# Will this change to a Trainium2 kernel pass its check?

The kernel runs 3 model parts in a row (swinl, vae, smol135) on the 8 cores of one Trainium2 chip. It is written with Tile and Bass and kept as a source tree under src/, which a build step joins into one file. The check builds it, runs it in the instruction-level simulator with the race detector on, and compares the outputs with a reference. The source before the change passes.

## The change

~~~diff
--- a/src/common/norms.py
+++ b/src/common/norms.py
@@ -10,11 +10,13 @@
     return st.dve(V.bn_aggr(out=mv, in_=stats.rearrange("p c s -> p (c s)")))
 def deviation(S, sd, var, eps):
     return S.activation(out=sd, in_=var, func=SQRT, bias=eps)
-def group_scale(m, bank, every, there, gain, bias):
+def group_scale(m, bank, every, there, gain, bias, fill=None):
     st, v, V = m.st, m.v, m.nc.vector
     ps = m.bank[bank][:, 0:64]
     st.wait("pe", there, m.stream.event(GROUP))
     e = st.pe(m.nc.tensor.matmul(ps, lhsT=m.c.group16, rhs=every[:].rearrange("p r c -> p (r c)"), start=True, stop=True))
+    if fill:
+        fill()
     st.wait("dve", e)
     e = st.dve(V.tensor_reduce(out=v.mom[:], in_=ps.rearrange("p (r c) -> p c r", r=8), axis=X, op=ALU.add))
     mean, square = (v.mom[:].rearrange("p (k c) -> p k c", c=2)[:, :, c] for c in range(2))
--- a/src/swinl/back.py
+++ b/src/swinl/back.py
@@ -21,9 +21,10 @@
     h2t, high = ln2.first(m, there, late, i)
     pipes.warm(m, 7, 5)
     low = mlp.run(m, h2t, high, later)
-    m.nc.scalar.preload_act_table_set("sqrt_and_others")
+    m.up1 = mlp.later_up(m, 0, 8)
     m.stat, read = out.stats(m, low)
     m.x2 = out.save(m, read)
+    m.nc.scalar.preload_act_table_set("sqrt_and_others")
     st.wait("pool", m.stat)
     for send in exchange.sends(m):
         send.to_all(m.v.st1[:, send.r, :], s.sum[:], m.got["st1"])
@@ -34,5 +35,4 @@
     m.sent1 = exchange.over(m)
     plan.landed(m, "dve", plan.GROUP)
     consts.rope(m)
-    m.up1 = mlp.later_up(m, 0, 8)
 
--- a/src/swinl/mlp.py
+++ b/src/swinl/mlp.py
@@ -65,7 +65,7 @@
     return m.st.pe(i)
 def later_up(m, a, b, *there):
     s, st = m.s, m.st
-    st.wait("pe", m.h2tb, m.x2, *there)
+    st.wait("pe", m.h2tb, *there)
     for u in range(a, b):
         i = up(m, u, m.bank[LATER[u // 8]][:, 64 * (u % 8) : 64 * (u % 8) + 64], s.h2tb, start=u % 8 == 0)
     return st.pe(i)
--- a/src/vae/first.py
+++ b/src/vae/first.py
@@ -17,7 +17,7 @@
         P.matmul(spots[o], lhsT=v.ct[0:2, 128 * o : 128 * o + 128], rhs=m.c.ones[0:2, 0 : XS - 1], start=o % 2 == 0, stop=False, skip_group_check=True)
     scale = norms.group_scale(m, NORM, v.st1, (m.got["st1"], 16), "vae_g_r1", "vae_b_r1")
     S.preload_act_table_set("silu_and_others")
-    m.up2 = mlp.later_up(m, 8, 16)
+    m.up2 = mlp.later_up(m, 8, 16, m.x2)
     there = gn.activate(m, v.s1, lambda k: v.xs[:, :, k], WIDE, 2, scale, (m.got["tail"], 2), m.x2)
     done = pipes.conv(m, spots, v.wc1, v.s1, [(e, w) for e, w in zip(there, m.loads["c1"])])
     S.preload_act_table_set("sqrt_and_others")
@@ -31,6 +31,6 @@
         send.finish()
     m.sent2 = exchange.over(m)
     m.folded = fold.run(m, (2, 3))
-    m.up3 = mlp.later_up(m, 16, 24)
+    pipes.warm(m, 7, 6)
     return spots
 
--- a/src/vae/normed.py
+++ b/src/vae/normed.py
@@ -1,9 +1,13 @@
-from src.common import exchange, norms
+from src.common import exchange, norms, pipes
 from src.common.api import ALU, IDENT
+from src.swinl import mlp
 from src.vae.config import ALL, N, NORM, TILES
 def run(m):
     v, st, V, S = m.v, m.st, m.nc.vector, m.nc.scalar
-    scale = norms.group_scale(m, NORM, v.st3, (m.got["st3"], 16), "vae_g_at", "vae_b_at")
+    def fill():
+        m.up3 = mlp.later_up(m, 16, 24)
+        pipes.warm(m, 0, 8)
+    scale = norms.group_scale(m, NORM, v.st3, (m.got["st3"], 16), "vae_g_at", "vae_b_at", fill)
     st.wait("dve", scale, m.xin)
     st.wait("act", scale, m.xin)
     out = []
~~~

## Review

The change moves the later_up calls for units 0-7 and 16-23 and drops the m.x2 wait from both. What do the bank choices and waits in src/swinl/mlp.py say?

~~~text
$ cat -n src/swinl/mlp.py | sed -n '1,80p'
1	from src.common.api import ALU, GELU
2	from src.common.consts import column
3	from src.swinl import ln2, oproj, plan
4	from src.swinl.config import HIDDEN
5	RING = (4, 5, 0, 1)
6	LATER = (5, 6, 7)
7	def split(m, batch, x1, *there):
8	    s, st, V, out = m.s, m.st, m.nc.vector, []
9	    for (ps, cols), e in zip(oproj.spots(m, batch), there):
10	        n = ps.shape[0]
11	        st.wait("dve", e)
12	        st.wait("dve", st.dve(V.tensor_copy(x1[:n, 0, cols], ps)))
13	        out.append(st.dve(V.tensor_tensor(out=x1[:n, 1, cols], in0=ps, in1=x1[:n, 0, cols], op=ALU.subtract)))
14	    return out
15	def up(m, u, ps, src, start=True):
16	    for k in range(6):
17	        i = m.nc.tensor.matmul(ps, lhsT=m.s.wup[u // 6][:, k, 128 * (u % 6) : 128 * (u % 6) + 128], rhs=src[:, k, :], start=start and k == 0, stop=k == 5, skip_group_check=True)
18	    return i
19	def down(m, u, spots, hid, first):
20	    for k, out in enumerate(spots):
21	        f = first + k
22	        i = m.nc.tensor.matmul(out, lhsT=m.s.wdn[u // 6][:, u % 6, 128 * f : 128 * f + 128], rhs=hid[:, u, :], start=u == 0 and k == 0, stop=u == HIDDEN - 1, skip_group_check=True)
23	    return i
24	def residual(m, spots, x1, first):
25	    P, n = m.nc.tensor, spots[0].shape[1]
26	    plan.landed(m, "pe", plan.BD)
27	    for k, out in enumerate(spots):
28	        cols = slice(128 * (first + k), 128 * (first + k) + 128)
29	        for part in range(2):
30	            P.matmul(out, lhsT=x1[:n, part, cols], rhs=m.c.eye[:n, :n], start=False, stop=False, skip_group_check=True)
31	        P.matmul(out, lhsT=m.s.bd[0:1, cols], rhs=m.c.ones[0:1, 0:n], start=False, stop=False, skip_group_check=True)
32	def gelu(m, u, ps, hid):
33	    return m.st.act(m.nc.scalar.activation(out=hid[:, u, :], in_=ps, func=GELU, bias=column(m, "swinl_b_up", u)))
34	def run(m, h2t, high, later):
35	    s, st = m.s, m.st
36	    tiles = [m.bank[6][:, 100 * k : 100 * k + 100] for k in range(4)]
37	    x1 = split(m, 0, s.x1, high, high)
38	    h2b = ln2.later(m, later)
39	    x1b = split(m, 1, s.x1b, h2b, h2b)
40	    done = []
41	    for u in range(HIDDEN):
42	        st.wait("pe", *(h2t if u == 0 else x1[u - 2 : u - 1] if u in (2, 3) else done[u - 4 : u - 3] if u >= 4 else ()), *m.loads["up", u // 6])
43	        ps = m.bank[RING[u % 4]][:, 0:100]
44	        st.wait("act", st.pe(up(m, u, ps, s.h2t)))
45	        done.append(gelu(m, u, ps, s.hid))
46	        if u == 18:
47	            m.h2tb = ln2.turn(m, h2b, x1b[1])
48	        if u >= 2:
49	            st.wait("pe", done[u - 2], *m.loads["down", (u - 2) // 6])
50	            down(m, u - 2, tiles, s.hid, 0)
51	            if u == 8:
52	                st.wait("pe", *x1)
53	                residual(m, tiles, s.x1, 0)
54	    for u in (HIDDEN - 2, HIDDEN - 1):
55	        st.wait("pe", done[u])
56	        i = down(m, u, tiles, s.hid, 0)
57	    return st.pe(i)
58	def rest(m, bank):
59	    s, tiles = m.s, [m.bank[bank][:, 100 * k : 100 * k + 100] for k in range(2)]
60	    m.st.wait("pe", *m.loads["rest"])
61	    for u in range(HIDDEN):
62	        i = down(m, u, tiles, s.hid, 4)
63	        if u == 1:
64	            residual(m, tiles, s.x1, 4)
65	    return m.st.pe(i)
66	def later_up(m, a, b, *there):
67	    s, st = m.s, m.st
68	    st.wait("pe", m.h2tb, m.x2, *there)
69	    for u in range(a, b):
70	        i = up(m, u, m.bank[LATER[u // 8]][:, 64 * (u % 8) : 64 * (u % 8) + 64], s.h2tb, start=u % 8 == 0)
71	    return st.pe(i)
72	def later_gelu(m, banks):
73	    m.nc.scalar.preload_act_table_set("gelu_apprx_tanh_and_others")
74	    out = []
75	    for u in range(HIDDEN):
76	        m.st.wait("act", banks[u // 8])
77	        out.append(gelu(m, u, m.bank[LATER[u // 8]][:, 64 * (u % 8) : 64 * (u % 8) + 64], m.s.hidb))
78	    return out
79	def later_down(m, hidden, a, b):
80	    s, st = m.s, m.st
~~~

Hazards named: first block into bank 5 without m.x2 beside the ring (4, 5, 0, 1) and out.stats; third block into bank 7 later; warm(7, 6) and warm(0, 8) over live banks; activation-table order. These need the consumers of the moved events. Where in src/ do m.up1, m.up2, m.up3, m.x2, m.h2tb, m.stat and the table preloads occur?

~~~text
$ grep -rnE 'up[123]\b|m\.x2|h2tb|m\.stat\b|preload_act|later_up|later_gelu|later_down|mlp\.rest' src
src/swinl/ln2.py:35:    S.preload_act_table_set("gelu_apprx_tanh_and_others")
src/swinl/ln2.py:57:        i = V.tensor_scalar(out=s.h2tb[:, f, :], in0=spot(f), scalar1=column(m, "swinl_g_m", f), scalar2=column(m, "swinl_b_m", f), op0=ALU.mult, op1=ALU.add)
src/swinl/mlp.py:47:            m.h2tb = ln2.turn(m, h2b, x1b[1])
src/swinl/mlp.py:66:def later_up(m, a, b, *there):
src/swinl/mlp.py:68:    st.wait("pe", m.h2tb, m.x2, *there)
src/swinl/mlp.py:70:        i = up(m, u, m.bank[LATER[u // 8]][:, 64 * (u % 8) : 64 * (u % 8) + 64], s.h2tb, start=u % 8 == 0)
src/swinl/mlp.py:72:def later_gelu(m, banks):
src/swinl/mlp.py:73:    m.nc.scalar.preload_act_table_set("gelu_apprx_tanh_and_others")
src/swinl/mlp.py:79:def later_down(m, hidden, a, b):
src/swinl/front.py:47:    nc.scalar.preload_act_table_set("natural_log_exp_and_others")
src/swinl/front.py:53:    nc.scalar.preload_act_table_set("sqrt_and_others")
src/swinl/back.py:24:    m.nc.scalar.preload_act_table_set("sqrt_and_others")
src/swinl/back.py:25:    m.stat, read = out.stats(m, low)
src/swinl/back.py:26:    m.x2 = out.save(m, read)
src/swinl/back.py:27:    st.wait("pool", m.stat)
src/swinl/back.py:30:        st.wait("pool", m.x2)
src/swinl/back.py:37:    m.up1 = mlp.later_up(m, 0, 8)
src/vae/first.py:19:    S.preload_act_table_set("silu_and_others")
src/vae/first.py:20:    m.up2 = mlp.later_up(m, 8, 16)
src/vae/first.py:21:    there = gn.activate(m, v.s1, lambda k: v.xs[:, :, k], WIDE, 2, scale, (m.got["tail"], 2), m.x2)
src/vae/first.py:23:    S.preload_act_table_set("sqrt_and_others")
src/vae/first.py:34:    m.up3 = mlp.later_up(m, 16, 24)
src/vae/queries.py:15:    hidden = mlp.later_gelu(m, (m.up1, m.up2, m.up3))
src/vae/fold.py:4:    st.wait("pe", m.h2tb, *m.loads["k"])
src/vae/attend.py:15:    mlp.later_down(m, hidden, 0, HIDDEN // 2)
src/vae/attend.py:16:    S.preload_act_table_set("exp_and_others")
src/vae/attend.py:38:    later = mlp.later_down(m, hidden, HIDDEN // 2, HIDDEN)
src/vae/second.py:17:    S.preload_act_table_set("silu_and_others")
src/vae/second.py:20:    S.preload_act_table_set("sqrt_and_others")
src/vae/second.py:37:    m.x2r = out.save_rest(m, 0, mlp.rest(m, 0))
src/vae/second.py:38:    m.yo = out.rows(m, 1, m.s.yo, out.tiles(m), m.x2, m.x2r)
src/common/arena.py:29:    ("s_xo", B, 768), ("s_xob", B, 768), ("s_bo", B, 768), ("s_bd", B, 768), ("s_h2", B, 768), ("s_h2b", B, 768), ("s_h2t", B, 6, 100), ("s_h2tb", B, 6, 64),
src/common/consts.py:58:    nc.scalar.preload_act_table_set("sqrt_and_others")
src/smol135/mlp.py:13:    S.preload_act_table_set("silu_and_others")
src/smol135/attn.py:15:    m.nc.scalar.preload_act_table_set("exp_and_others")
src/smol135/scores.py:40:    S.preload_act_table_set("sqrt_and_others")
src/smol135/prep.py:3:    st.wait("pool", m.up3, m.conv2)
~~~

Any block may also be refused for its imports or names. Which files are in src/?

~~~text
$ wc -l src/*
    1 src/NAME
  206 src/build.py
   15 src/common/api.py
   96 src/common/arena.py
   87 src/common/consts.py
   32 src/common/cores.py
   74 src/common/exchange.py
   33 src/common/norms.py
   41 src/common/order.py
   32 src/common/pipes.py
   16 src/common/softmax.py
   28 src/common/stream.py
   21 src/main.py
   65 src/schedule.py
   29 src/smol135/attn.py
    4 src/smol135/config.py
   15 src/smol135/keys.py
   34 src/smol135/mix.py
   44 src/smol135/mlp.py
   14 src/smol135/plan.py
   10 src/smol135/prep.py
   25 src/smol135/project.py
   24 src/smol135/rms.py
   22 src/smol135/rope.py
   41 src/smol135/scores.py
   85 src/swinl/attn.py
   37 src/swinl/back.py
   22 src/swinl/config.py
   55 src/swinl/front.py
   57 src/swinl/ln1.py
   58 src/swinl/ln2.py
   87 src/swinl/mlp.py
   24 src/swinl/oproj.py
   29 src/swinl/out.py
   34 src/swinl/plan.py
   45 src/swinl/qkv.py
   83 src/vae/attend.py
    5 src/vae/config.py
   35 src/vae/first.py
    9 src/vae/fold.py
   22 src/vae/gn.py
   23 src/vae/normed.py
   10 src/vae/plan.py
   31 src/vae/queries.py
   10 src/vae/rows.py
   38 src/vae/second.py
 1808 total
~~~

The grep gave readers of m.up3 at src/vae/queries.py:15 and src/smol135/prep.py:3, and m.up3 must exist before each. src/schedule.py appeared in the file list. Which order of phases does it set between the first convolution, src/smol135/prep.py and src/vae/normed.py?

~~~text
$ cat -n src/schedule.py | sed -n '1,65p'
1	from contextlib import ExitStack
2	from concourse import mybir
3	from src.common import arena, consts, cores, exchange, order, stream
4	from src.common.api import BF16
5	from src.smol135 import attn as decode_attn
6	from src.smol135 import mlp as decode_mlp
7	from src.smol135 import prep as decode_prep
8	from src.swinl import back as swinl_back
9	from src.swinl import front as swinl_front
10	from src.vae import attend, first, normed, queries, second
11	from src.vae import rows as vae_rows
12	class Machine:
13	    pass
14	def run(tc, ins, outs):
15	    with ExitStack() as stack:
16	        m = Machine()
17	        m.tc, m.nc, m.ins, m.outs = tc, tc.nc, ins, outs
18	        arena.draw(m, stack)
19	        m.lanes = [order.lanes(m, n) for n in "abcd"]
20	        m.stream = stream.Stream(m)
21	        exchange.place(m)
22	        consts.place(m)
23	        nc = m.nc
24	        m.y0, m.y1 = nc.dram_tensor("y0_all", [1280, 768], BF16), nc.dram_tensor("y1_all", [768, 512], BF16)
25	        with tc.manual_schedule(engines={mybir.EngineType.Pool, mybir.EngineType.SP}):
26	            layers(m)
27	def section(m, n, name, stages):
28	    m.st, done = order.Steps(m, m.lanes[n]), {}
29	    m.used.clear()
30	    with m.tc.tile_critical(name=name, done=done):
31	        stages(m)
32	        for lane in order.Lanes._fields:
33	            if m.st.count[lane]:
34	                done[m.st.last(lane)] = order.whole(m.used.values())
35	        if n == 0:
36	            for event, views in m.stream.finished().items():
37	                done.setdefault(event, []).extend(views)
38	def layers(m):
39	    s, v, d = m.s, m.v, m.d
40	    section(m, 0, "layers", through_vae)
41	    exchange.collect(m, m.y0, [(lambda r: m.y0[96 * cores.BLOCKS[r] : 96 * cores.BLOCKS[r] + 96, :], s.yo[:96, :]), (lambda r: m.y0[768 + 64 * r : 832 + 64 * r, :], s.yob[:64, :])])
42	    store(m, 0, m.y0, [(slice(0, 96), s.yo[:96, :]), (slice(768, 832), s.yob[:64, :])], [slice(96, 768), slice(832, 1280)])
43	    section(m, 1, "decode_attn", decode_attn.run)
44	    exchange.gather(m, d.x1all, d.x1[:].rearrange("p f b -> p (f b)"), "R p f -> S p R f")
45	    exchange.collect(m, m.y1, [(lambda r: m.y1[96 * cores.BLOCKS[r] : 96 * cores.BLOCKS[r] + 96, :], v.yo[:96, :])])
46	    store(m, 1, m.y1, [(slice(0, 96), v.yo[:96, :])], [slice(96, 768)])
47	    section(m, 2, "decode_mlp", decode_mlp.share)
48	    exchange.reduce_to_first(m, d.parts, d.part)
49	    section(m, 3, "decode_total", decode_mlp.total)
50	    m.nc.sync.dma_start(out=m.outs[2][:, :], in_=d.yo[:16, 0:576])
51	def through_vae(m):
52	    swinl_back.run(m, swinl_front.run(m))
53	    second.run(m, first.run(m))
54	    h = normed.run(m)
55	    decode_prep.run(m)
56	    q2, hidden = queries.run(m, h)
57	    yt = attend.run(m, q2, hidden)
58	    vae_rows.run(m, 0, yt)
59	def store(m, n, there, own, others):
60	    for arm in m.tc.SwitchCoreId([mybir.EngineType.SP], n=exchange.ARMS):
61	        if arm.logical % 8 == 0:
62	            for rows, mine in own:
63	                m.nc.sync.dma_start(out=m.outs[n][rows, :], in_=mine)
64	            for rows in others:
65	                m.nc.sync.dma_start(out=m.outs[n][rows, :], in_=there[rows, :])
~~~

prep runs after normed, so m.up3 exists. src/smol135/prep.py:3 waits on m.up3 on the pool engine. What does it overwrite or load after that wait?

~~~text
$ cat -n src/smol135/prep.py | sed -n '1,10p'
1	def run(m):
2	    d, st, G = m.d, m.st, m.nc.gpsimd
3	    st.wait("pool", m.up3, m.conv2)
4	    fills = [(d.sc[:, 11, :], -1e30)] + [(t[:], 0.0) for t in (d.vnew, d.kr, d.qr, d.raw, d.swap, d.x, d.x1, d.part, d.parts)]
5	    fills += [(t[64:128, 4, :], 0.0) for t in (d.w3, d.wg, d.wu)]
6	    for view, value in fills:
7	        if view.shape[0] < 128:
8	            st.wait("pool", st.pool(i))
9	        i = G.memset(view, value)
10	    return st.pool(i)
~~~

The warm calls take a bank and a count. What does warm write, with which start flags, and does it wait?

~~~text
$ cat -n src/common/pipes.py | sed -n '1,32p'
1	from src.common.api import BF16
2	def dense(m, spots, w, *sources):
3	    st, out = m.st, []
4	    for o in range(4):
5	        at = 0
6	        for src in sources:
7	            n = src.shape[2]
8	            for k in range(4):
9	                i = m.nc.tensor.matmul(spots[o][:, at : at + n], lhsT=w[:, k, 128 * o : 128 * o + 128], rhs=src[:, k, :], start=k == 0, stop=k == 3)
10	            at += n
11	        out.append(st.pe(i))
12	    return out
13	def pairs(m, banks, n):
14	    return [m.bank[banks[o // 2]][:, 256 * (o % 2) : 256 * (o % 2) + n] for o in range(4)]
15	def conv(m, spots, w, src, there):
16	    st, P, n, out = m.st, m.nc.tensor, spots[0].shape[1], []
17	    for k in range(4):
18	        st.wait("pe", *there[k])
19	        for o in range(4):
20	            for j in range(3):
21	                i = P.matmul(spots[o], lhsT=w[:, k, j, 128 * o : 128 * o + 128], rhs=src[:, k, j : j + n], start=False, stop=k == 3 and j == 2, skip_group_check=True)
22	            if k == 3 and o % 2:
23	                out.append(st.pe(i))
24	    return out
25	def flips(m, bank, blocks):
26	    ps = m.bank[bank][: blocks[0].shape[1]].bitcast(BF16)
27	    for n, block in enumerate(blocks):
28	        i = m.nc.tensor.transpose(out=ps[:, 128 * n : 128 * n + 128], in_=block, identity=m.c.eye)
29	    return ps[:, 0 : 128 * len(blocks)], m.st.pe(i)
30	def warm(m, bank, n, start=True):
31	    for _ in range(n):
32	        m.nc.tensor.matmul(m.bank[bank][:, 256:512], lhsT=m.c.eye, rhs=m.c.tab16[:], start=start, stop=True, skip_group_check=True)
~~~

warm starts matmuls into columns 256 to 511 of its bank with no wait. Which banks do the VAE files use, which could meet warm(7, 6), warm(0, 8) and the moved blocks?

~~~text
$ grep -rnE 'bank|warm|NORM|spots|import' src/vae
src/vae/first.py:1:from src.common import exchange, norms, pipes
src/vae/first.py:2:from src.swinl import mlp
src/vae/first.py:3:from src.vae import fold, gn, plan
src/vae/first.py:4:from src.vae.config import FIRST, N, NORM, TILES, WIDE, XS
src/vae/first.py:14:    spots = pipes.pairs(m, FIRST, XS - 1)
src/vae/first.py:17:        P.matmul(spots[o], lhsT=v.ct[0:2, 128 * o : 128 * o + 128], rhs=m.c.ones[0:2, 0 : XS - 1], start=o % 2 == 0, stop=False, skip_group_check=True)
src/vae/first.py:18:    scale = norms.group_scale(m, NORM, v.st1, (m.got["st1"], 16), "vae_g_r1", "vae_b_r1")
src/vae/first.py:22:    done = pipes.conv(m, spots, v.wc1, v.s1, [(e, w) for e, w in zip(there, m.loads["c1"])])
src/vae/first.py:26:        i = V.bn_stats(out=v.st2l[:, 6 * k : 6 * k + 6], in_=spots[k][:, 1 : 1 + N])
src/vae/first.py:35:    return spots
src/vae/queries.py:1:from src.common import pipes
src/vae/queries.py:2:from src.common.api import ALU
src/vae/queries.py:3:from src.common.consts import column
src/vae/queries.py:4:from src.smol135 import plan as decode_plan
src/vae/queries.py:5:from src.swinl import mlp
src/vae/queries.py:6:from src.vae import plan
src/vae/queries.py:7:from src.vae.config import ALL, NORM, SCALE, TILES
src/vae/queries.py:16:    spots = [m.bank[o][:, 0:ALL] for o in range(TILES)]
src/vae/queries.py:18:    for o, e in enumerate(pipes.dense(m, spots, v.wq, v.h, v.h8)):
src/vae/queries.py:20:        q = st.dve(V.tensor_scalar(out=v.qt[:, o, :], in0=spots[o], scalar1=column(m, "vae_b_q", o), scalar2=None, op0=ALU.add))
src/vae/queries.py:22:    there = pipes.dense(m, spots, v.wkt, v.qt)
src/vae/queries.py:23:    row = m.bank[NORM][0:1, 0:ALL]
src/vae/queries.py:29:        out, ps = (v.q2[:, o, :], spots[o]) if o < TILES else (v.row[0:1, :], row)
src/vae/config.py:5:FIRST, SECOND, NORM = (0, 1), (2, 3), 4
src/vae/rows.py:1:from src.common.api import BF16, COPY
src/vae/rows.py:2:from src.vae.config import N, TILES
src/vae/rows.py:3:def run(m, bank, yt):
src/vae/rows.py:5:    ps = m.bank[bank][:N, 0:256].bitcast(BF16)
src/vae/gn.py:1:from src.common.api import ALU, AP, SILU
src/vae/gn.py:2:from src.swinl.plan import EDGE
src/vae/gn.py:3:from src.vae.config import TILES
src/vae/fold.py:1:from src.common import pipes
src/vae/fold.py:2:def run(m, banks):
src/vae/fold.py:5:    for n, bank in enumerate(banks):
src/vae/fold.py:6:        ps, e = pipes.flips(m, bank, [v.wk[:, c, 128 * e : 128 * e + 128] for e in (2 * n, 2 * n + 1) for c in range(4)])
src/vae/normed.py:1:from src.common import exchange, norms
src/vae/normed.py:2:from src.common.api import ALU, IDENT
src/vae/normed.py:3:from src.vae.config import ALL, N, NORM, TILES
src/vae/normed.py:6:    scale = norms.group_scale(m, NORM, v.st3, (m.got["st3"], 16), "vae_g_at", "vae_b_at")
src/vae/attend.py:1:from src.common import pipes, softmax
(72 lines in all)
~~~

Hazard: third block now runs after src/vae/second.py, and warm(0, 8) follows it. Which instructions there use banks 0 and 7?

~~~text
$ cat -n src/vae/second.py | sed -n '1,38p'
1	from src.common import exchange, norms, pipes
2	from src.common.api import IDENT
3	from src.swinl import mlp, out
4	from src.swinl import plan as layer1
5	from src.vae import gn
6	from src.vae.config import ALL, HALO, N, NORM, SECOND, TAIL, TILES, WIDE, XS
7	def run(m, first):
8	    v, st, V, S, P = m.v, m.st, m.nc.vector, m.nc.scalar, m.nc.tensor
9	    st.wait("sp", m.sent2)
10	    m.loads["rest"] = m.stream.send(layer1.down_rest(m), depth=4)
11	    scale = norms.group_scale(m, NORM, v.st2, (m.got["st2"], 16), "vae_g_r2", "vae_b_r2")
12	    spots = pipes.pairs(m, SECOND, XS - 2)
13	    st.wait("pe", *m.biases[2:], m.folded)
14	    for o in range(TILES):
15	        P.matmul(spots[o], lhsT=v.b2[0:1, 128 * o : 128 * o + 128], rhs=m.c.ones[0:1, 0 : XS - 2], start=o % 2 == 0, stop=False, skip_group_check=True)
16	        P.matmul(spots[o], lhsT=m.c.eye, rhs=v.xs[:, HALO:XS, o], start=False, stop=False, skip_group_check=True)
17	    S.preload_act_table_set("silu_and_others")
18	    there = gn.activate(m, v.s2, lambda k: first[k], WIDE - 2, 1, scale)
19	    done = pipes.conv(m, spots, v.wc2, v.s2, [(e, w) for e, w in zip(there, m.loads["c2"])])
20	    S.preload_act_table_set("sqrt_and_others")
21	    for k in range(TILES):
22	        st.wait("dve", done[k // 2])
23	        i = V.bn_stats(out=v.st3l[:, 6 * k : 6 * k + 6], in_=spots[k][:, 0:N])
24	        if k % 2:
25	            e = st.dve(i)
26	            st.wait("act", e)
27	            for j in (k - 1, k):
28	                S.activation(out=v.xin[:, j, 0:N], in_=spots[j][:, 0:N], func=IDENT)
29	                m.xin = st.act(S.activation(out=v.xin[:, j, N:ALL], in_=spots[j][:, WIDE : WIDE + TAIL], func=IDENT))
30	    e = gn.moments(m, v.st3l[:], N, v.m2[:], v.sum3[:], e)
31	    st.wait("pool", e)
32	    for send in exchange.sends(m):
33	        send.to_all(v.st3[:, send.r, :], v.sum3[:], m.got["st3"])
34	        send.finish()
35	    m.sent3 = exchange.over(m)
36	    m.conv2 = done[-1]
37	    m.x2r = out.save_rest(m, 0, mlp.rest(m, 0))
38	    m.yo = out.rows(m, 1, m.s.yo, out.tiles(m), m.x2, m.x2r)
~~~

Hazard: wup and h2tb must stay live until the third block, now after the second convolution. Which tiles share bytes with wup, h2tb and wc2 in src/common/arena.py?

~~~text
$ cat -n src/common/arena.py | sed -n '1,80p'
1	from src.common.api import BF16, F32, U8
2	SBUF_BYTES = 207 * 1024
3	B, F = BF16, F32
4	CONST = [
5	    ("c_tab32", F, 428), ("c_tab16", B, 256), ("c_ones", B, 128), ("c_ones32", F, 128), ("c_eps", F, 3),
6	    ("c_rows0", B, 128), ("c_vec0", F, 6), ("c_rows1", B, 128), ("c_vec1", F, 88), ("c_edge", F, 2),
7	    ("v_xs", B, 118, 4), ("v_st1", F, 8, 8), ("v_st2", F, 8, 8), ("v_st3", F, 8, 8), ("d_rt", F, 2, 2, 2),
8	]
9	ATT = [
10	    ("s_x", B, 3, 768), ("s_h", B, 3, 768), ("s_ht", B, 6, 320), ("s_wq", B, 6, 384), ("s_wk", B, 6, 384), ("s_wv", B, 6, 384),
11	    ("s_bias0", B, 4, 576), ("s_bias1", B, 4, 576), ("s_bias2", B, 4, 576), ("s_bv", B, 384),
12	    ("s_qt", B, 3, 320), ("s_qz", B, 3, 4, 320), ("s_kt", B, 3, 320), ("s_v", B, 3, 384), ("s_p", B, 15, 384), ("s_mx", F, 32),
13	    ("s_pt", B, 4, 2, 1024), ("s_ln", F, 320), ("s_rec", F, 2, 320), ("s_st", F, 3, 2, 6), ("s_mv", F, 3, 2), ("s_rs", F, 6), ("s_gb16", B, 2, 6), ("s_gb", F, 2, 6),
14	]
15	CONVS = [("v_wc1", B, 4, 3, 512), ("v_wc2", B, 4, 3, 512)]
16	CONVS_NEXT = [("d_w3", B, 5, 960), ("d_wo", B, 9, 576), ("d_wg", B, 5, 192), ("d_wu", B, 5, 192)]
17	ATT_NEXT = [
18	    ("v_wk", B, 4, 512), ("v_wkt", B, 4, 512), ("v_wq", B, 4, 512), ("v_wv", B, 4, 512), ("v_wo", B, 4, 512),
19	    ("d_kn", B, 6, 11, 128), ("d_vn", B, 6, 11, 128), ("v_ht", B, 8, 4, 96), ("v_xin", F, 4, 112),
20	]
21	BACK_FIRST = [("s_wo", B, 6, 768)]
22	BACK_NEXT = [
23	    ("v_s1", B, 4, 119), ("v_s2", B, 4, 118), ("v_ct", B, 512), ("v_b2", B, 512), ("v_st2l", F, 24), ("v_st3l", F, 24), ("v_m2", F, 4, 2), ("v_sum2", F, 8), ("v_sum3", F, 8),
24	    ("v_mom", F, 8), ("v_d", F, 4), ("v_sd", F, 4), ("v_ng", F, 4), ("v_sc", F, 4), ("v_sh", F, 4), ("v_h", B, 4, 96), ("v_h8", B, 4, 16), ("v_qt", B, 4, 112), ("v_q2", B, 4, 112),
25	    ("v_row", B, 112), ("v_bk", B, 4), ("v_one", B, 384),
26	]
27	BACK = [
28	    ("s_mix0", B, 320), ("s_mix1", B, 320), ("s_mix2", B, 320), ("s_ma0", B, 2, 100), ("s_ma1", B, 2, 100), ("s_ma2", B, 2, 100), ("s_mb", B, 3, 2, 64),
29	    ("s_xo", B, 768), ("s_xob", B, 768), ("s_bo", B, 768), ("s_bd", B, 768), ("s_h2", B, 768), ("s_h2b", B, 768), ("s_h2t", B, 6, 100), ("s_h2tb", B, 6, 64),
30	    ("s_x1", B, 2, 768), ("s_x1b", B, 2, 768), ("s_hid", B, 24, 100), ("s_hidb", B, 24, 64), ("s_st2", F, 2, 6), ("s_mv2", F, 2), ("s_rs2", F, 2), ("s_nb2", F, 1),
31	    ("s_st2b", F, 2, 6), ("s_mv2b", F, 2), ("s_rs2b", F, 1), ("s_xr", B, 2, 100), ("s_yb", B, 6, 64), ("s_yo", B, 768), ("s_yob", B, 768), ("s_st1", F, 24), ("s_m2", F, 4, 2), ("s_sum", F, 8), ("s_nil", F, 8),
32	]
33	UP = [(f"s_wup{c}", B, 6, 768) for c in range(4)]
34	UP_NEXT = [
35	    ("v_hn", B, 8, 512), ("v_p", B, 768), ("v_mx", F, 4), ("v_rec", F, 112), ("v_pt", B, 8, 112), ("v_ph", B, 4, 112), ("v_mix", B, 4, 112), ("v_yt", B, 4, 112), ("v_yo", B, 512),
36	    ("d_wd", B, 2, 576), ("d_raw", B, 896), ("d_swap", B, 896), ("d_vnew", B, 3, 2, 64), ("d_sc", F, 12, 36), ("d_e", B, 12, 36), ("d_qa", F, 3, 18), ("d_qr", B, 2, 9, 2), ("d_kr", B, 3, 2),
37	    ("d_nx", F, 18), ("d_mx", F, 18), ("d_m18", F, 1), ("d_dg", F, 18), ("d_mb", F, 18), ("d_es", F, 18), ("d_rec", F, 18), ("d_rs2", F, 18, 2), ("d_un", F, 18, 2), ("d_mix", B, 2, 9),
38	    ("d_x", F, 5, 2), ("d_sq", B, 80), ("d_r", F, 32), ("d_t", F, 80), ("d_h", B, 80), ("d_x1", F, 5, 2), ("d_x1all", F, 8, 10),
39	    ("d_hid", B, 32), ("d_gs", F, 32), ("d_part", F, 80), ("d_parts", F, 8, 80), ("d_tot", F, 80), ("d_y2", B, 80), ("d_yo", B, 640),
40	]
41	DOWN = [(f"s_wdn{c}", B, 6, 768) for c in range(4)]
42	STRETCHES = (((CONST,),), ((ATT,), (((CONVS,), (CONVS_NEXT,)), ATT_NEXT)), ((BACK_FIRST,), (BACK_NEXT,)), ((BACK,),), ((UP,), (UP_NEXT,)), ((DOWN,),))
43	class Owner:
44	    def __init__(self, used):
45	        self._used, self._named = used, {}
46	    def name(self, name, value, *tensors):
47	        self._named[name] = value, tensors
48	    def __getattr__(self, name):
49	        value, tensors = self._named[name]
50	        for t in tensors:
51	            self._used[t.name] = t
52	        return value
53	class Banks(list):
54	    def __init__(self, banks, used):
55	        super().__init__(banks)
56	        self._used = used
57	    def __getitem__(self, n):
58	        bank = super().__getitem__(n)
59	        self._used[bank.name] = bank
60	        return bank
61	def size(entry):
62	    n = 4 if entry[1] == F32 else 2
63	    for d in entry[2:]:
64	        n *= d
65	    return -(-n // 32) * 32
66	def draw(m, stack):
67	    nc = m.nc
68	    stack.enter_context(nc.sbuf_tensor("arena", [128, SBUF_BYTES], U8))
69	    base = nc.sbuf_base - SBUF_BYTES
70	    m.used, m.placed = {}, {}
71	    for owner in "csvd":
72	        setattr(m, owner, Owner(m.used))
73	    def lay(entries, at):
74	        for e in entries:
75	            t = nc.alloc_sbuf_tensor_at(e[0], [128, *e[2:]], e[1], offset=base + at)
76	            getattr(m, e[0][0]).name(e[0][2:], t, t)
77	            m.placed[t.name] = t
78	            at += size(e)
79	        return at
80	    def stretch(uses, at):
~~~

UP_NEXT lies over s_wup. Hazard: m.x2 was awaited by the tensor engine early and may have covered bank 6 readers. What do stats and save in src/swinl/out.py wait for, and on which engines?

~~~text
$ cat -n src/swinl/out.py | sed -n '1,29p'
1	from src.common.api import BF16, COPY
2	from src.common.cores import BLOCK, HALO
3	from src.vae import gn
4	def stats(m, there):
5	    s, st, V = m.s, m.st, m.nc.vector
6	    st.wait("dve", there)
7	    for k in range(4):
8	        i = V.bn_stats(out=s.st1[:, 6 * k : 6 * k + 6], in_=m.bank[6][:, 100 * k + HALO : 100 * k + HALO + BLOCK])
9	    read = st.dve(i)
10	    return gn.moments(m, s.st1[:], BLOCK, s.m2[:], s.sum[:], read), read
11	def save(m, there):
12	    m.st.wait("act", there)
13	    return m.st.act(m.nc.scalar.activation(out=m.v.xs[:, 0:100, :].rearrange("p t k -> p k t"), in_=m.bank[6][:, 0:400].rearrange("p (k t) -> p k t", k=4), func=COPY))
14	def save_rest(m, bank, there):
15	    m.st.wait("act", there)
16	    return m.st.act(m.nc.scalar.activation(out=m.s.xr[:].rearrange("p k t -> p (k t)"), in_=m.bank[bank][:, 0:200], func=COPY))
17	def rows(m, bank, out, tiles, *there, on="dve"):
18	    st, n = m.st, tiles[0].shape[1]
19	    ps = m.bank[bank][:n, 0:384].bitcast(BF16)
20	    st.wait("pe", *there)
21	    for f, tile in enumerate(tiles):
22	        i = m.nc.tensor.transpose(out=ps[:, 128 * f : 128 * f + 128], in_=tile, identity=m.c.eye)
23	    st.wait(on, st.pe(i))
24	    if on == "act":
25	        return st.act(m.nc.scalar.activation(out=out[:n, :], in_=ps, func=COPY))
26	    return st.dve(m.nc.vector.tensor_copy(out[:n, :], ps))
27	def tiles(m):
28	    own = slice(HALO, HALO + BLOCK)
29	    return [m.v.xs[:, own, f] for f in range(4)] + [m.s.xr[:, f, own] for f in range(2)]
~~~

Bank 0 is read by save_rest before rows, which awaits m.x2r on the tensor engine. Hazard: tiles of UP_NEXT, such as d_wd, d_sc, v_hn, are written over s_wup. Which loads or writes does src/vae/queries.py issue, and after which waits?

~~~text
$ cat -n src/vae/queries.py | sed -n '1,31p'
1	from src.common import pipes
2	from src.common.api import ALU
3	from src.common.consts import column
4	from src.smol135 import plan as decode_plan
5	from src.swinl import mlp
6	from src.vae import plan
7	from src.vae.config import ALL, NORM, SCALE, TILES
8	def run(m, h):
9	    v, st, V, P = m.v, m.st, m.nc.vector, m.nc.tensor
10	    st.wait("sp", m.conv2, *((m.got[f"h{r}"], 2) for r in range(8)))
11	    m.loads["v"], m.loads["o"] = ([e] for e in m.stream.send(plan.attention(m, "v", "o")))
12	    m.stream.send(decode_plan.projections(m) + decode_plan.cache(m, "k", range(6)) + decode_plan.cache(m, "v", range(6)) + decode_plan.out(m) + decode_plan.mlp(m))
13	    V.memset(v.one[0:1, :], 1.0)
14	    bias = st.dve(V.tensor_copy(v.bk[:], column(m, "vae_b_k", n=4)))
15	    hidden = mlp.later_gelu(m, (m.up1, m.up2, m.up3))
16	    spots = [m.bank[o][:, 0:ALL] for o in range(TILES)]
17	    st.wait("pe", *h, m.xin, m.yo, *m.loads["q"])
18	    for o, e in enumerate(pipes.dense(m, spots, v.wq, v.h, v.h8)):
19	        st.wait("dve", e)
20	        q = st.dve(V.tensor_scalar(out=v.qt[:, o, :], in0=spots[o], scalar1=column(m, "vae_b_q", o), scalar2=None, op0=ALU.add))
21	    st.wait("pe", q, bias)
22	    there = pipes.dense(m, spots, v.wkt, v.qt)
23	    row = m.bank[NORM][0:1, 0:ALL]
24	    for e in range(TILES):
25	        i = P.matmul(row, lhsT=v.bk[:, e : e + 1], rhs=v.qt[:, e, :], start=e == 0, stop=e == TILES - 1)
26	    there.append(st.pe(i))
27	    for o, e in enumerate(there):
28	        st.wait("dve", e)
29	        out, ps = (v.q2[:, o, :], spots[o]) if o < TILES else (v.row[0:1, :], row)
30	        q2 = st.dve(V.tensor_scalar(out=out, in0=ps, scalar1=SCALE, scalar2=None, op0=ALU.mult))
31	    return q2, hidden
~~~

Besides these, which lines of src/ touch the UP_NEXT names from v_hn to d_qa, so that a write ahead of the moved third block would be seen?

~~~text
$ grep -rnE 'v\.(hn|p|mx|rec|pt|ph|mix|yt|yo)\b|\bd\.(wd|raw|swap|vnew|sc|e|qa)\b' src
src/vae/rows.py:8:        i = m.nc.tensor.transpose(out=ps[:, 128 * k : 128 * k + 128], in_=v.yt[:, k, 0:N], identity=m.c.eye)
src/vae/rows.py:10:    return st.act(m.nc.scalar.activation(out=v.yo[:N, :], in_=ps, func=COPY))
src/vae/attend.py:12:    return e, v.hn[:N, 2 * n : 2 * n + 2, :].rearrange("p r c -> p (r c)"), ps
src/vae/attend.py:29:        best.append(softmax.neg_max(V, v.mx[:ALL, c : c + 1], ps))
src/vae/attend.py:31:    top = st.dve(V.tensor_tensor(out=v.mx[:ALL, 2:3], in0=v.mx[:ALL, 0:1], in1=v.mx[:ALL, 1:2], op=ALU.min))
src/vae/attend.py:41:        e = st.act(softmax.exp(S, v.p[:ALL, 384 * c : 384 * c + 384], scores[c], v.mx[:ALL, 2:3]))
src/vae/attend.py:45:            i = P.transpose(out=ps[:, ALL * t : ALL * t + ALL], in_=v.p[:ALL, N * (4 * c + t) : N * (4 * c + t) + N], identity=m.c.eye[:ALL, :ALL])
src/vae/attend.py:47:        pt = st.dve(V.tensor_copy(v.pt[:N, 4 * c : 4 * c + 4, :].rearrange("p t q -> p (t q)"), ps))
src/vae/attend.py:58:        i = P.matmul(sums, lhsT=m.c.ones[:N, :], rhs=v.pt[:N, t, :], start=t == 0, stop=t == 7)
src/vae/attend.py:60:    rec = st.dve(V.reciprocal(v.rec[:], sums))
src/vae/attend.py:64:            i = P.matmul(here[c], lhsT=v.hn[:N, t, 128 * c : 128 * c + 128], rhs=v.pt[:N, t, :], start=t == 0, stop=t == 7)
src/vae/attend.py:66:        ph = st.dve(V.tensor_tensor(out=v.ph[:, c, :], in0=here[c], in1=v.rec[:], op=ALU.mult))
src/vae/attend.py:70:    for o, e in enumerate(pipes.dense(m, spots, v.wv, v.ph)):
src/vae/attend.py:74:            mix[0] = st.dve(V.tensor_scalar(out=v.mix[:, o, :], in0=spots[o], scalar1=b, scalar2=None, op0=ALU.add))
src/vae/attend.py:76:            mix[1] = st.act(S.activation(out=v.mix[:, o, :], in_=spots[o], func=IDENT, bias=b))
src/vae/attend.py:79:    for o, e in enumerate(pipes.dense(m, spots, v.wo, v.mix)):
src/vae/attend.py:81:        yt = st.dve(V.scalar_tensor_tensor(out=v.yt[:, o, :], in0=spots[o], scalar=column(m, "vae_b_o", o), in1=v.xin[:, o, :], op0=ALU.add, op1=ALU.add))
src/schedule.py:45:    exchange.collect(m, m.y1, [(lambda r: m.y1[96 * cores.BLOCKS[r] : 96 * cores.BLOCKS[r] + 96, :], v.yo[:96, :])])
src/schedule.py:46:    store(m, 1, m.y1, [(slice(0, 96), v.yo[:96, :])], [slice(96, 768)])
src/smol135/mix.py:12:                i = P.matmul(total, lhsT=m.c.ones[:], rhs=d.e[:, n, :], start=n == 0, stop=n == BLOCKS)
src/smol135/mix.py:15:            lhs = d.vn[:, j, t, :] if t < BLOCKS else d.vnew[:, j % 3, :, :].rearrange("p c i -> p (c i)")
src/smol135/mix.py:16:            i = P.matmul(m.bank[values][:, COLS * j : COLS * j + COLS], lhsT=lhs, rhs=d.e[:, t, COLS * j : COLS * j + COLS], start=t + j == 0, stop=t == BLOCKS, skip_group_check=True)
src/smol135/mlp.py:29:            i = P.matmul(m.bank[3][:n, N * f : N * f + N], lhsT=d.wd[:96, j, 128 * f : 128 * f + n], rhs=d.hid[:96, N * j : N * j + N], start=j == 0, stop=j == 1)
src/smol135/project.py:7:    e = st.dve(V.tensor_copy(d.x[:, 0:4, :], m.v.yt[:, :, ds(m.pid_dve * 2 + N, 2)]))
src/smol135/project.py:19:        raw = st.act(S.activation(out=d.raw[:2, 64 + a : 64 + b], in_=rows(g, b - a), func=COPY))
src/smol135/project.py:23:            swap = V.tensor_copy(halves(d.swap)[:, :, c, :], halves(d.raw)[:, :, 1 - c, :])
src/smol135/project.py:25:    return raw, swap, st.dve(V.tensor_copy(d.vnew[:2, :, 0, :], rows(3, 192).rearrange("p (h i) -> p h i", i=64)))
src/smol135/rope.py:7:    for src, bank, there in ((d.raw, banks[0], raw), (d.swap, banks[1], swap)):
src/smol135/rope.py:19:        tmp, trig = d.qa[rows, n, 0 : 2 * heads].rearrange("p (b h) -> p b h", b=2), d.rt[rows, :, scale, half]
src/smol135/plan.py:14:    return tall(m, d.wg[:], "w_gate") + tall(m, d.wu[:], "w_up") + [(d.wd[:96, :, :], m.ins["smol135_w_down"][:, :].rearrange("(j p) o -> p j o", p=96))]
src/smol135/scores.py:18:    e = st.dve(V.tensor_tensor(out=d.sc[0:2, BLOCKS, :], in0=m.bank[new][0:2, 0:36], in1=m.c.newmask[0:2, :], op=ALU.add))
src/smol135/scores.py:20:    V.tensor_reduce(out=d.nx[0:2, :], in_=d.sc[0:2, BLOCKS, :].rearrange("p (j c) -> p j c", c=2), axis=X, op=ALU.max)
src/smol135/scores.py:33:    low = st.dve(V.tensor_tensor(out=d.sc[:, 0:6, :].rearrange("p t (j c) -> p t j c", c=2), in0=pairs(ps[:, 0:216], 6), in1=spread(6), op=ALU.subtract))
src/smol135/scores.py:34:    V.tensor_tensor(out=d.sc[:, 6:11, :].rearrange("p t (j c) -> p t j c", c=2), in0=pairs(ps[:, 216:396], 5), in1=spread(5), op=ALU.subtract)
src/smol135/scores.py:35:    new = d.sc[:, 11:12, :].rearrange("p t (j c) -> p t j c", c=2)
src/smol135/scores.py:39:        out.append(st.act(S.activation(out=d.e[:, 6 * h : 6 * h + 6, :], in_=d.sc[:, 6 * h : 6 * h + 6, :], func=EXP)))
src/smol135/prep.py:4:    fills = [(d.sc[:, 11, :], -1e30)] + [(t[:], 0.0) for t in (d.vnew, d.kr, d.qr, d.raw, d.swap, d.x, d.x1, d.part, d.parts)]
~~~

DMA of d_wd starts at offset 15712, inside s_wup1. Whether COPY, which save now runs under the gelu set, is held there stays open. Does the changed kernel pass the check?

## Verdict

1. The change runs the first up block before stats, the third inside the st3 group_scale, adds two warms, and puts the sqrt preload after save.
2. Bank 5, first block: mlp.py:42-55 made the tensor engine wait for done[22] and done[23], after the ring's last bank 5 reader, done[21]. h2tb is awaited. Stats and save read bank 6; the second block, which overwrites it, now waits m.x2, and save itself waits for stats' read.
3. Bank 0, warm(0, 8): rows (out.py:20) awaited m.x2r, and conv2 followed activate's reads of first. Columns 256 to 511 hold nothing awaited.
4. Bank 7: warm(7, 6) precedes unit 16, whose start is set (mlp.py:70). Warm(0, 8) misses bank 7.
5. s_wup: sp waits conv2 and the h arrivals, not m.up3 (queries.py:10), but d_wd spans offsets 15712 to 18016 of UP; units 16 to 23 read from 18432 on. Pool fills wait m.up3 (prep.py:3). The v_ tiles end at 15712, before d_wd.
6. Deadlock: the third block waits h2tb, already met; prep follows its issue (schedule.py:54-55), as do the gelus.
7. Open: the gather into d_x1all, after the section (schedule.py:44), and COPY under the gelu set (ln2.py:35). Neither outweighs the closed hazards; the kernel likely passes.

Forecast: passes.

## The check

~~~text
tile_stack_swinl_vae_smol135.py: 44 modules, 1653 lines
Relative error of output 0 in the simulator: 3.999e-03
Relative error of output 1 in the simulator: 4.591e-03
Relative error of output 2 in the simulator: 5.544e-03
1 passed
~~~

## What the pass rests on

The verdict's result was a pass, with relative errors 3.999e-03, 4.591e-03 and 5.544e-03. With m.x2 gone from later_up itself, the wait passed at src/vae/first.py:20 guards bank 6. Does the check fail when that argument alone is removed?

The second up block writes bank 6 (LATER[1]) on the tensor engine. The activation in save (src/swinl/out.py:13) reads bank 6, columns 0 to 399, on the scalar engine, and m.x2 is its event. The st1 arrivals in group_scale cover stats alone, since back.py sends st1 before the pool engine waits for m.x2. Without m.x2 at src/vae/first.py:20 nothing read orders the read before the overwrite, so the race detector should report a race on bank 6.

~~~diff
--- a/src/vae/first.py
+++ b/src/vae/first.py
@@ -17,7 +17,7 @@
         P.matmul(spots[o], lhsT=v.ct[0:2, 128 * o : 128 * o + 128], rhs=m.c.ones[0:2, 0 : XS - 1], start=o % 2 == 0, stop=False, skip_group_check=True)
     scale = norms.group_scale(m, NORM, v.st1, (m.got["st1"], 16), "vae_g_r1", "vae_b_r1")
     S.preload_act_table_set("silu_and_others")
-    m.up2 = mlp.later_up(m, 8, 16, m.x2)
+    m.up2 = mlp.later_up(m, 8, 16)
     there = gn.activate(m, v.s1, lambda k: v.xs[:, :, k], WIDE, 2, scale, (m.got["tail"], 2), m.x2)
     done = pipes.conv(m, spots, v.wc1, v.s1, [(e, w) for e, w in zip(there, m.loads["c1"])])
     S.preload_act_table_set("sqrt_and_others")
~~~

A PsumBankConflict is likely between the tensor engine's matmul of the second up block into bank 6 and the scalar engine's COPY activation of save that reads bank 6.

~~~text
tile_stack_swinl_vae_smol135.py: 44 modules, 1653 lines
E   concourse.bass_interp.WorkerRaceCondition: Worker process crashed during simulation: 1 (exit code 1), 2 (exit code 1), 4 (exit code 1), 5 (exit code 1), 6 (exit code 1), 8 (exit code 1)
E   Worker 1 raised bass_rust.PsumBankConflict: PSUM bank conflict (core 0): PE WRITE(bank6) and the earlier Activation READ(bank6) both use PSUM bank 6, partitions 0-31, and nothing orders them: the earlier instruction is Activation instruction #94 and engine PE is only synchronized with Activation instructions through #93. Two engines may not access one 2048-byte PSUM bank within the same 32-partition quadrant at the same time, reads included and whether or not their bytes overlap (here partitions 0-127 on Activation and 0-127 on PE): the bank is one single-ported RAM per partition and the hardware does not arbitrate. On trn2 the NEFF runs to completion and NRT reports TRAINIUM_NC_ERROR_TYPE_PSUM_COLLISION (NRT_EXEC_COMPLETED_WITH_ERR, code 1004), a colliding read can return corrupted data and a colliding Activation or DVE write is mostly dropped; measured for every pairing of a PE write, an Activation read or write and a DVE read or write in one block, clean across quadrants and across banks. Order the two with a semaphore wait, or put them on different banks. (neuron-cc's schedul
E   Prior Instruction I-4555 : ACT Activation wait:S[a_dve]>=89 out=[dt.bfloat16@timed_kernel/v_xs_104_set:[[472, 128], [1, 4], [4, 100]]] in=[dt.float32@bank6_set:[[512, 128], [1, 400]], 0, 1, 0] func=ActivationFunctionType.Copy  update:S[a_act]++1 layer=timed_kernel
E   Current Instruction I-5137 :  PE Matmult out=[dt.float32@bank6_set:[[512, 128], [1, 64]]] in=[dt.bfloat16@timed_kernel/s_h2tb_185_set:[[384, 128], [1, 64]], dt.bfloat16@timed_kernel/s_wup1_206_set+256:[[4608, 128], [1, 128]]] start_tensor_calc=True stop_tensor_calc=False tile_size=(128, 128) tile_position=(0, 0)  layer=timed_kernel
E   Prior READ AP: PhysicalAccessPattern(ap=[[512, 128], [1, 400]], offset=0, dtype=dt.float32, dynamic_ap_info=None, memref='bank6', memsetref='bank6_set', shape_register=None, bass_ap=None)
E   Current WRITE AP: PhysicalAccessPattern(ap=[[512, 128], [1, 64]], offset=0, dtype=dt.float32, dynamic_ap_info=None, memref='bank6', memsetref='bank6_set', shape_register=None, bass_ap=None)
E   Prior Instruction Traceback:
E     File "test_sim_stack_swinl_vae_smol135.py", line 1161, in test_tile_stack_swinl_vae_smol135
E       _rtest()
E     File "test_sim_stack_swinl_vae_smol135.py", line 867, in test_tile_stack_swinl_vae_smol135
E       _ret = tile_stack_swinl_vae_smol135_kernel(tc, ins, outs)
E     File "src/main.py:21, in tile_stack_swinl_vae_smol135_kernel
E       schedule__run(tc, ins, outs)
E     File "src/schedule.py:26, in schedule__run
E       schedule__layers(m)
E     File "src/schedule.py:40, in schedule__layers
E       schedule__section(m, 0, "layers", schedule__through_vae)
E     File "src/schedule.py:31, in schedule__section
E       stages(m)
E     File "src/schedule.py:52, in schedule__through_vae
E       swinl_back__run(m, swinl_front__run(m))
E     File "src/swinl/back.py:26, in swinl_back__run
E       m.x2 = swinl_out__save(m, read)
E     File "src/swinl/out.py:13, in swinl_out__save
E       return m.st.act(m.nc.scalar.activation(out=m.v.xs[:, 0:100, :].rearrange("p t k -> p k t"), in_=m.bank[6][:, 0:400].rearrange("p (k t) -> p k t", k=4), func=common_api__COPY))
E   Current Instruction Traceback:
E     File "test_sim_stack_swinl_vae_smol135.py", line 1161, in test_tile_stack_swinl_vae_smol135
E       _rtest()
E     File "test_sim_stack_swinl_vae_smol135.py", line 867, in test_tile_stack_swinl_vae_smol135
E       _ret = tile_stack_swinl_vae_smol135_kernel(tc, ins, outs)
E     File "src/main.py:21, in tile_stack_swinl_vae_smol135_kernel
E       schedule__run(tc, ins, outs)
E     File "src/schedule.py:26, in schedule__run
E       schedule__layers(m)
E     File "src/schedule.py:40, in schedule__layers
E       schedule__section(m, 0, "layers", schedule__through_vae)
E     File "src/schedule.py:31, in schedule__section
E       stages(m)
E     File "src/schedule.py:53, in schedule__through_vae
E       vae_second__run(m, vae_first__run(m))
...
E       i = swinl_mlp__up(m, u, m.bank[swinl_mlp__LATER[u // 8]][:, 64 * (u % 8) : 64 * (u % 8) + 64], s.h2tb, start=u % 8 == 0)
E     File "src/swinl/mlp.py:17, in swinl_mlp__up
E       i = m.nc.tensor.matmul(ps, lhsT=m.s.wup[u // 6][:, k, 128 * (u % 6) : 128 * (u % 6) + 128], rhs=src[:, k, :], start=start and k == 0, stop=k == 5, skip_group_check=True)
E   (The other workers' errors are in this exception's `raised`, and on stderr.)
1 failed
~~~

## Why

The change takes m.x2 out of later_up in src/swinl/mlp.py, and src/vae/first.py passes it back for units 8 to 15, which write bank 6. That wait orders those matmuls after the activation in save (src/swinl/out.py), which reads bank 6. The changed kernel passed; with that argument alone removed, the check failed on this pair: worker 1 raised PsumBankConflict, with PE synchronized with Activation only through instruction 93 while the read is 94. The runs do not isolate what keeps the first block in bank 5, the later third block in bank 7, or the added warms safe.

In these runs the second up block held where the tensor engine had waited for m.x2 before overwriting bank 6, and failed where that wait was absent.

Read before the verdict: src/swinl/mlp.py:1-80, src/schedule.py:1-65, src/smol135/prep.py:1-10, src/common/pipes.py:1-32, src/vae/second.py:1-38, src/common/arena.py:1-80, src/swinl/out.py:1-29, src/vae/queries.py:1-31.
